# Will this change to a Trainium2 kernel pass its check?

The kernel runs 3 model parts in a row (bertb, ebf, cerebras) on the 8 cores of one Trainium2 chip. It is written with Tile and Bass and kept as a source tree under src/, which a build step joins into one file. The check builds it, runs it in the instruction-level simulator with the race detector on, and compares the outputs with a reference. The source before the change passes.

## The change

~~~diff
--- a/src/bertb/load.py
+++ b/src/bertb/load.py
@@ -8,9 +8,10 @@
     for key in ("b_q", "b_k", "b_v"):
         heads += [(key, i(key)[0:128], 128), (key + " c", i(key)[128:192], 64)]
     plain = [(key, i(key)[:], 128) for key in ("b_o", "g_a", "b_a", "b_up", "b_down", "g_m", "b_m")]
-    vec = Vectors(w, "b", w.arena.ring(7), heads + plain)
+    return Vectors(w, "b", heads + plain)
+def turn_vectors(w, vec):
+    vec.turn(w.arena.ring(7))
     vec.scaled("b_q scaled", "b_q", 2, SCALE)
-    return vec
 def start(w):
     x = w.ins["bertb_x"]
     raw = w.arena.tile("b.xn", [128, TOKENS // 128, 128 * BLOCKS])
--- a/src/cerebras/attention.py
+++ b/src/cerebras/attention.py
@@ -12,8 +12,8 @@
         lambda h, t: queries[:, h, :],
         lambda h: keys[:, h, :],
         lambda h, kt: values[:, kt, 128 * h:128 * (h + 1)],
+        lambda h, t: mask[:],
         done,
-        lambda h, t: mask[:],
     )
     return mix_t
 
--- a/src/cerebras/load.py
+++ b/src/cerebras/load.py
@@ -7,7 +7,7 @@
 def vectors(w):
     i = lambda key: w.ins["cerebras_" + key]
     keys = ("b_q", "b_k", "b_v", "g_a", "b_a", "b_o", "g_m", "b_m", "b_up", "b_down")
-    return Vectors(w, "c", w.arena.ring(7), [(key, i(key)[:], 128) for key in keys])
+    return Vectors(w, "c", [(key, i(key)[:], 128) for key in keys])
 def mask(w):
     p = np.arange(QUERIES)
     table = np.zeros((2, QUERIES, TOKENS), mybir.dt.np(BF16))
--- a/src/common/attend.py
+++ b/src/common/attend.py
@@ -1,46 +1,56 @@
-from src.common.linear import add_out, chain, copy_out
-from src.common.world import Act, Alu, Axis, BF16, F32
-def unit(w, cfg, rings, t, h, q, k, v, mix, bias=None):
-    nc, name, m, keys = w.nc, cfg.name, cfg.tile, cfg.keys
-    turn = t * cfg.heads + h
-    scores = rings["s"].tile([128, keys])
-    for lo in range(0, keys, 512):
-        hi = min(lo + 512, keys)
-        nc.tensor.matmul(scores[:m, lo:hi], q, k[:, lo:hi], start=True, stop=True)
-    stat = w.arena.tile(name + ".stat", [128, 4], F32, copy=turn % 4)
-    if bias is None:
-        source = scores[:m, :]
-        nc.vector.tensor_reduce(stat[:m, 0:1], source, Axis.X, Alu.max, negate=True)
-    else:
-        shifted = w.arena.tile(name + ".s", [128, keys], F32, copy=turn % 2)
-        source = shifted[:m, :]
-        nc.vector.tensor_tensor_reduce(source, scores[:m, :], bias, 1.0, -3.0e38, Alu.add, Alu.max, stat[:m, 1:2])
+from src.common.linear import chain, copy_out
+from src.common.world import Act, Alu, BF16, F32
+class Units:
+    def __init__(self, w, cfg, rings, q, k, v, bias, done):
+        self.w, self.cfg, self.rings = w, cfg, rings
+        self.q, self.k, self.v, self.bias, self.done = q, k, v, bias, done
+        self.p, self.pt, self.stat = {}, {}, {}
+    def tile(self, name, shape, dtype, copies, u):
+        return self.w.arena.tile(f"{self.cfg.name}.{name}", shape, dtype, copy=u % copies)
+    def scores(self, u):
+        cfg, nc, m = self.cfg, self.w.nc, self.cfg.tile
+        t, h = divmod(u, cfg.heads)
+        s = self.rings["s"].tile([128, cfg.keys])
+        for lo in range(0, cfg.keys, 512):
+            hi = min(lo + 512, cfg.keys)
+            nc.tensor.matmul(s[:m, lo:hi], self.q(h, t), self.k(h)[:, lo:hi], start=True, stop=True)
+        stat = self.stat[u] = self.tile("stat", [128, 4], F32, 4, u)
+        shifted = self.tile("s", [128, cfg.keys], F32, 2, u)
+        nc.vector.tensor_tensor_reduce(shifted[:m, :], s[:m, :], self.bias(h, t), 1.0, -3.0e38, Alu.add, Alu.max, stat[:m, 1:2])
         nc.vector.tensor_scalar(stat[:m, 0:1], stat[:m, 1:2], -1.0, None, Alu.mult)
-    p = w.arena.tile(name + ".p", [128, keys], copy=turn % 2)
-    nc.scalar.activation(p[:m, :], source, Act.Exp, bias=stat[:m, 0:1], accum_out=stat[:m, 2:3])
-    nc.vector.reciprocal(stat[:m, 3:4], stat[:m, 2:3])
-    tiles = keys // 128
-    pt = w.arena.tile(name + ".pt", [128, tiles, m], copy=turn % 2)
-    for lo in range(0, tiles, cfg.turn):
-        n = min(cfg.turn, tiles - lo)
-        turned = rings["t"].tile([128, n, m], BF16)
-        for i in range(n):
-            c = 128 * (lo + i)
-            nc.tensor.transpose(turned[:, i, :], p[:m, c:c + 128], w.identity[:m, :m])
-        copy_out(w, pt[:, lo:lo + n, :], turned[:])
-    out = rings["o"].tile([128, cfg.dim])
-    chain(nc, out[:m, :], [(pt[:, kt, :], v(kt)) for kt in range(tiles)])
-    nc.vector.tensor_scalar(mix, out[:m, :], stat[:m, 3:4], None, Alu.mult)
-def attend(w, cfg, rings, q, k, v, done, bias=None):
-    for t in range(cfg.tiles):
-        mix = w.arena.tile(cfg.name + ".mix", [128, cfg.heads * cfg.dim], copy=t % 2)
-        for h in range(cfg.heads):
-            view = mix[:cfg.tile, cfg.dim * h:cfg.dim * (h + 1)]
-            unit(w, cfg, rings, t, h, q(h, t), k(h), lambda kt: v(h, kt), view, bias and bias(h, t))
-        blocks = cfg.heads * cfg.dim // cfg.block
-        turned = rings["t"].tile([128, blocks, cfg.tile], BF16)
-        for b in range(blocks):
-            rows = mix[:cfg.tile, cfg.block * b:cfg.block * (b + 1)]
-            w.nc.tensor.transpose(turned[:cfg.block, b, :], rows, w.identity[:cfg.tile, :cfg.tile])
-        done(t, turned)
+        p = self.p[u] = self.tile("p", [128, cfg.keys], BF16, 2, u)
+        nc.scalar.activation(p[:m, :], shifted[:m, :], Act.Exp, bias=stat[:m, 0:1], accum_out=stat[:m, 2:3])
+    def turn(self, u):
+        cfg, nc, m = self.cfg, self.w.nc, self.cfg.tile
+        tiles = cfg.keys // 128
+        pt = self.pt[u] = self.tile("pt", [128, tiles, m], BF16, 2, u)
+        turned = self.rings["t"].tile([128, tiles, m], BF16)
+        for i in range(tiles):
+            nc.tensor.transpose(turned[:, i, :], self.p[u][:m, 128 * i:128 * (i + 1)], self.w.identity[:m, :m])
+        nc.vector.reciprocal(self.stat[u][:m, 3:4], self.stat[u][:m, 2:3])
+        copy_out(self.w, pt[:], turned[:])
+    def mix(self, u):
+        cfg, nc, m = self.cfg, self.w.nc, self.cfg.tile
+        t, h = divmod(u, cfg.heads)
+        if h == 0:
+            self.mixed = self.tile("mix", [128, cfg.heads * cfg.dim], BF16, 2, t)
+        out = self.rings["o"].tile([128, cfg.dim])
+        chain(nc, out[:m, :], [(self.pt[u][:, kt, :], self.v(h, kt)) for kt in range(cfg.keys // 128)])
+        nc.vector.tensor_scalar(self.mixed[:m, cfg.dim * h:cfg.dim * (h + 1)], out[:m, :], self.stat[u][:m, 3:4], None, Alu.mult)
+        if h == cfg.heads - 1:
+            blocks = cfg.heads * cfg.dim // cfg.block
+            turned = self.rings["t"].tile([128, blocks, m], BF16)
+            for b in range(blocks):
+                rows = self.mixed[:m, cfg.block * b:cfg.block * (b + 1)]
+                nc.tensor.transpose(turned[:cfg.block, b, :], rows, self.w.identity[:m, :m])
+            self.done(t, turned)
+def attend(w, cfg, rings, q, k, v, bias, done):
+    units, n = Units(w, cfg, rings, q, k, v, bias, done), cfg.tiles * cfg.heads
+    for step in range(n + 2):
+        if step < n:
+            units.scores(step)
+        if 1 <= step <= n:
+            units.turn(step - 1)
+        if step >= 2:
+            units.mix(step - 2)
 
--- a/src/common/exchange.py
+++ b/src/common/exchange.py
@@ -3,13 +3,13 @@
 from src.common.world import ALL, CORES
 POOL, SP = mybir.EngineType.Pool, mybir.EngineType.SP
 ARMS = 128
-def push(w, out, in_, **pattern):
+def push(w, out, in_, hold=False, **pattern):
     with w.tc.collective(replica_groups=ALL, shared_outs=[out], sems=1) as cc:
         (landed,) = cc.sems
         inc = cc.remote_dma_broadcast_einops(out, in_, remote_sem=landed, **pattern)
-        cc.wait_inc(landed, inc, acquire=[out])
+        cc.wait_inc(landed, inc, acquire=[out], block_collective=hold)
 def gather(w, every, mine):
-    push(w, every, mine, repeat="R p f -> S p R f")
+    push(w, every, mine, hold=True, repeat="R p f -> S p R f")
 class ToFirst:
     def __init__(self, w, every):
         self.w, self.every = w, every
--- a/src/common/vectors.py
+++ b/src/common/vectors.py
@@ -1,30 +1,28 @@
 from src.common.world import Alu, BF16, F32
 SPARE = 8
 class Vectors:
-    def __init__(self, w, name, ring, specs):
-        nc, self.first = w.nc, {}
-        rows = sum(v.shape[0] // width for _, v, width in specs)
-        self.w, self.free = w, rows
+    def __init__(self, w, name, specs):
+        self.w, self.name, self.first, self.stages = w, name, {}, []
+        rows = 0
+        for group in _groups(specs):
+            used = sum(n for *_, n in group)
+            stage = w.arena.tile(name + ".rows", [128, 128], copy=len(self.stages) % 2)
+            if any(width < 128 for _, _, width, _ in group):
+                w.nc.vector.memset(stage[:used, :], 0.0)
+            at = 0
+            for key, v, width, n in group:
+                w.nc.gpsimd.dma_start(out=stage[at:at + n, :width], in_=v.rearrange("(n p) -> n p", p=width))
+                self.first[key] = rows + at
+                at += n
+            self.stages.append((stage, rows, used))
+            rows += used
+        self.free = rows
         self.columns = w.arena.tile(name + ".vec", [128, rows + SPARE], F32)
-        base, group = 0, []
-        for spec in [*specs, None]:
-            n = spec[1].shape[0] // spec[2] if spec else 0
-            if spec is None or sum(g[3] for g in group) + n > 128:
-                used = sum(g[3] for g in group)
-                stage = w.arena.tile(name + ".rows", [128, 128], copy=base // 128 % 2)
-                if any(g[2] < 128 for g in group):
-                    nc.vector.memset(stage[:used, :], 0.0)
-                at = 0
-                for key, v, width, m in group:
-                    nc.gpsimd.dma_start(out=stage[at:at + m, :width], in_=v.rearrange("(n p) -> n p", p=width))
-                    self.first[key] = base + at
-                    at += m
-                turned = ring.tile([128, used], BF16)
-                nc.tensor.transpose(turned[:], stage[:used, :], w.identity[:used, :used])
-                nc.vector.tensor_copy(self.columns[:, base:base + used], turned[:])
-                base, group = base + used, []
-            if spec:
-                group.append((*spec, n))
+    def turn(self, ring):
+        for stage, base, used in self.stages:
+            turned = ring.tile([128, used], BF16)
+            self.w.nc.tensor.transpose(turned[:], stage[:used, :], self.w.identity[:used, :used])
+            self.w.nc.vector.tensor_copy(self.columns[:, base:base + used], turned[:])
     def scaled(self, key, source, n, factor):
         a, b = self.first[source], self.free
         self.w.nc.vector.tensor_scalar(self.columns[:, b:b + n], self.columns[:, a:a + n], factor, None, Alu.mult)
@@ -32,4 +30,14 @@
     def col(self, key, k=0, low=0, high=128):
         c = self.first[key] + k
         return self.columns[low:high, c:c + 1]
+def _groups(specs):
+    groups, used = [[]], 0
+    for key, v, width in specs:
+        n = v.shape[0] // width
+        if used + n > 128:
+            groups.append([])
+            used = 0
+        groups[-1].append((key, v, width, n))
+        used += n
+    return groups
 
--- a/src/ebf/attention.py
+++ b/src/ebf/attention.py
@@ -15,8 +15,8 @@
         lambda h, t: queries[h][:, m * t:m * (t + 1)],
         lambda h: keys[h],
         lambda h, kt: values[:, kt, 64 * h:64 * (h + 1)],
+        lambda h, t: bias[:, t, h, :],
         done,
-        lambda h, t: bias[:, t, h, :],
     )
     push(w, recv[:], mix_t[:], rearrange="R p c (S j) -> S p R c j")
     return recv
--- a/src/ebf/load.py
+++ b/src/ebf/load.py
@@ -12,7 +12,7 @@
     specs.append(("b_v", i("b_v")[:], 96))
     specs += [(key, i(key)[:], 128) for key in (*SIX, "b_in", "g_s", "b_s", "b_mup")]
     specs += [(key, i(key).rearrange("j n -> (j n)"), 128) for key in ("taps", "merge_taps")]
-    return Vectors(w, "e", w.arena.ring(7), specs)
+    return Vectors(w, "e", specs)
 def mask(w):
     table = np.ones((8, SEGMENTS, SPAN), mybir.dt.np(BF16))
     table[0, 0, :REACH] = 0
--- a/src/schedule.py
+++ b/src/schedule.py
@@ -46,6 +46,9 @@
     consts.make(w)
     b_vec = b_load.vectors(w)
     x_t = b_load.turn(w, x)
+    b_load.turn_vectors(w, b_vec)
+    e_vec = e_load.vectors(w)
+    c_vec = c_load.vectors(w)
     shifted = e_load.shifted_bias(w)
     mask = e_load.mask(w)
     causal = c_load.mask(w)
@@ -64,8 +67,8 @@
         maxima.step()
     own = b_qkv.own_tokens(w, x_t)
     recv = b_attention.attention(w, heads, b_vec, maxima)
-    e_vec = e_load.vectors(w)
-    c_vec = c_load.vectors(w)
+    e_vec.turn(w.arena.ring(2))
+    c_vec.turn(w.arena.ring(2))
     x1 = b_proj.proj(w, recv, own, b_vec)
     w.table(GELU)
     w.stream.advance("b.up")
@@ -78,9 +81,9 @@
     x = y[:, :, 64:160]
     w.stream.advance("e.in")
     mine, every = e_hand_in.start(w, x)
-    sent = b_out.send(w, y)
     ha, hg = e_hand_in.finish(w, mine, every, e_vec)
     w.stream.advance("e.qkv")
+    sent = b_out.send(w, y)
     q, k, v = e_qkv.qkv(w, ha, e_vec)
     w.stream.advance("e.att")
     recv = e_attention.attention(w, q, k, v, w.stream["e.bias"], e_vec)
~~~

## Review

In which order does the schedule issue the vector loads?

~~~text
$ cat -n src/schedule.py | sed -n '1,80p'
1	from contextlib import ExitStack
2	from concourse import mybir
3	from src.bertb import attention as b_attention
4	from src.bertb import ffn as b_ffn
5	from src.bertb import load as b_load
6	from src.bertb import out as b_out
7	from src.bertb import plan as b_plan
8	from src.bertb import proj as b_proj
9	from src.bertb import qkv as b_qkv
10	from src.bertb.config import KEY_TILES
11	from src.cerebras import attention as c_attention
12	from src.cerebras import ffn as c_ffn
13	from src.cerebras import hand_in as c_hand_in
14	from src.cerebras import load as c_load
15	from src.cerebras import out as c_out
16	from src.cerebras import plan as c_plan
17	from src.cerebras import proj as c_proj
18	from src.cerebras import qkv as c_qkv
19	from src.common import consts
20	from src.common.arena import Arena
21	from src.common.stream import Stream
22	from src.common.world import EXP, GELU, World
23	from src.ebf import attention as e_attention
24	from src.ebf import gate as e_gate
25	from src.ebf import hand_in as e_hand_in
26	from src.ebf import load as e_load
27	from src.ebf import merge as e_merge
28	from src.ebf import mlp as e_mlp
29	from src.ebf import out as e_out
30	from src.ebf import plan as e_plan
31	from src.ebf import proj as e_proj
32	from src.ebf import qkv as e_qkv
33	from src.ebf.config import MERGE_TAPS, NEAR, SEGMENTS, TAPS, WIDE
34	PE, ACT, DVE = mybir.EngineType.PE, mybir.EngineType.Activation, mybir.EngineType.DVE
35	def run(tc, ins, outs):
36	    with ExitStack() as stack:
37	        w = World(tc, ins, outs)
38	        w.arena = Arena(w, stack, [*consts.ITEMS, *b_plan.ITEMS, *e_plan.ITEMS, *c_plan.ITEMS])
39	        w.stream = Stream(w, [*b_plan.LOADS, *e_plan.LOADS, *c_plan.LOADS])
40	        with tc.manual_schedule(engines={PE, ACT, DVE}):
41	            layers(w)
42	def layers(w):
43	    x = b_load.start(w)
44	    w.table(EXP)
45	    w.stream.advance("b.in")
46	    consts.make(w)
47	    b_vec = b_load.vectors(w)
48	    x_t = b_load.turn(w, x)
49	    shifted = e_load.shifted_bias(w)
50	    mask = e_load.mask(w)
51	    causal = c_load.mask(w)
52	    w.stream.advance("b.qkv")
53	    e_load.position_bias(w, shifted)
54	    w.stream.advance("b.qkv 2")
55	    heads = b_qkv.Heads(w, x_t, b_vec)
56	    heads.keys(0)
57	    heads.queries(0)
58	    maxima = b_attention.Maxima(w, heads)
59	    for part in (heads.keys, heads.queries):
60	        part(1)
61	        maxima.step()
62	    for t in range(KEY_TILES):
63	        heads.values(t)
64	        maxima.step()
65	    own = b_qkv.own_tokens(w, x_t)
66	    recv = b_attention.attention(w, heads, b_vec, maxima)
67	    e_vec = e_load.vectors(w)
68	    c_vec = c_load.vectors(w)
69	    x1 = b_proj.proj(w, recv, own, b_vec)
70	    w.table(GELU)
71	    w.stream.advance("b.up")
72	    diag = e_load.diagonals(w, e_vec, "e.diag", "taps", TAPS)
73	    hid = b_ffn.up(w, x1, b_vec)
74	    w.table(EXP)
75	    w.stream.advance("b.down")
76	    diag3 = e_load.diagonals(w, e_vec, "e.diag3", "merge_taps", MERGE_TAPS)
77	    y = b_ffn.down(w, hid, x1, b_vec)
78	    x = y[:, :, 64:160]
79	    w.stream.advance("e.in")
80	    mine, every = e_hand_in.start(w, x)
~~~

How does the arena place a tile, what is a copy, and how does ring(n) give PSUM banks to its callers?

~~~text
$ cat -n src/common/arena.py | sed -n '1,56p'
1	from dataclasses import dataclass
2	from src.common.steps import index
3	from src.common.world import BF16, F32
4	SBUF_BYTES = 206 * 1024
5	BANK = 2048
6	ALIGN = 64
7	@dataclass
8	class Item:
9	    name: str
10	    size: int
11	    first: str
12	    last: str
13	    copies: int = 1
14	    offset: int = -1
15	    def bytes(self):
16	        return -(-self.size // ALIGN) * ALIGN * self.copies
17	    def meets(self, other):
18	        return index(self.first) <= index(other.last) and index(other.first) <= index(self.last)
19	def layout(items):
20	    placed = []
21	    for item in sorted(items, key=lambda i: (-i.bytes(), index(i.first))):
22	        at = 0
23	        for other in sorted((o for o in placed if o.meets(item)), key=lambda o: o.offset):
24	            if at + item.bytes() <= other.offset:
25	                break
26	            at = max(at, other.offset + other.bytes())
27	        item.offset = at
28	        assert at + item.bytes() <= SBUF_BYTES, f"no room for {item.name}: {at + item.bytes()}"
29	        placed.append(item)
30	    return {item.name: item for item in placed}
31	class Arena:
32	    def __init__(self, world, stack, items):
33	        self.items = layout(items)
34	        assert len(self.items) == len(items)
35	        self.pool = stack.enter_context(world.tc.sbuf_pool(name="arena", bufs=1))
36	        self.banks = stack.enter_context(world.tc.psum_pool(name="banks", bufs=1))
37	        self.made = 0
38	    def tile(self, name, shape, dtype=BF16, copy=0):
39	        item = self.items[name]
40	        size = 4 if dtype == F32 else 2
41	        for n in shape[1:]:
42	            size *= n
43	        assert size <= item.size and copy < item.copies, (name, size, item.size)
44	        self.made += 1
45	        step = -(-item.size // ALIGN) * ALIGN
46	        return self.pool.tile(shape, dtype, offset=item.offset + copy * step, name=f"{name.replace('.', '_')}_{self.made}")
47	    def ring(self, *starts):
48	        return Ring(self, starts)
49	class Ring:
50	    def __init__(self, arena, starts):
51	        self.arena, self.starts, self.turn = arena, starts, 0
52	    def tile(self, shape, dtype=F32):
53	        start = self.starts[self.turn % len(self.starts)]
54	        self.turn += 1
55	        self.arena.made += 1
56	        return self.arena.banks.tile(shape, dtype, offset=start * BANK, name=f"bank{start}_{self.arena.made}")
~~~

The arena keeps items whose step intervals meet on separate bytes and lets others share bytes, so intervals bear on placement. Which steps and sizes do the Item entries of e.rows, e.vec, c.rows and c.vec declare?

~~~text
$ grep -rnE 'Item\(' src
src/ebf/plan.py:15:    Item("e.rows", 256, "b.in", "b.proj", 2),
src/ebf/plan.py:16:    Item("e.vec", 1024, "b.in", "e.mlp"),
src/ebf/plan.py:17:    Item("e.mask", 240, "b.in", "e.proj"),
src/ebf/plan.py:18:    Item("e.diag", 21504, "b.up", "e.gate"),
src/ebf/plan.py:19:    Item("e.diag3", 9216, "b.down", "e.merge"),
src/ebf/plan.py:20:    Item("e.bias", 18432, "b.qkv", "e.att"),
src/ebf/plan.py:21:    Item("e.mine", 1152, "e.in", "e.in"),
src/ebf/plan.py:22:    Item("e1.sq", 1152, "e.in", "e.in"),
src/ebf/plan.py:23:    Item("e1.rstd", 384, "e.in", "e.in"),
src/ebf/plan.py:24:    Item("e.every", 9216, "b.down", "e.in"),
src/ebf/plan.py:25:    Item("e.ha", 9240, "e.in", "e.qkv"),
src/ebf/plan.py:26:    Item("e.halo", 288, "e.in", "e.in"),
src/ebf/plan.py:27:    Item("e.hg", 1440, "e.in", "e.gate"),
src/ebf/plan.py:28:    Item("e.q", 816, "e.qkv", "e.att", 3),
src/ebf/plan.py:29:    Item("e.k", 1536, "e.qkv", "e.att", 3),
src/ebf/plan.py:30:    Item("e.v", 2304, "e.qkv", "e.att"),
src/ebf/plan.py:31:    Item("e.s", 3072, "e.att", "e.att", 2),
src/ebf/plan.py:32:    Item("e.p", 1536, "e.att", "e.att", 2),
src/ebf/plan.py:33:    Item("e.pt", 1224, "e.att", "e.att", 2),
src/ebf/plan.py:34:    Item("e.stat", 16, "e.att", "e.att", 4),
src/ebf/plan.py:35:    Item("e.mix", 384, "e.att", "e.att", 2),
src/ebf/plan.py:36:    Item("e.mixT", 1632, "e.att", "e.proj"),
src/ebf/plan.py:37:    Item("e.recv", 1632, "e.att", "e.proj"),
src/ebf/plan.py:38:    Item("e.both", 2880, "e.gate", "e.gate", 2),
src/ebf/plan.py:39:    Item("e2.sq", 2880, "e.gate", "e.gate"),
src/ebf/plan.py:40:    Item("e2.rstd", 480, "e.gate", "e.gate"),
src/ebf/plan.py:41:    Item("e.prod", 2448, "e.gate", "e.gate"),
src/ebf/plan.py:42:    Item("e.pair", 2448, "e.gate", "e.merge"),
src/ebf/plan.py:43:    Item("e.merged", 2304, "e.merge", "e.merge"),
src/ebf/plan.py:44:    Item("e.x2", 1152, "e.merge", "e.mlp"),
src/ebf/plan.py:45:    Item("e.h2", 1152, "e.mlp", "e.mlp"),
src/ebf/plan.py:46:    Item("e3.sq", 1152, "e.mlp", "e.mlp"),
src/ebf/plan.py:47:    Item("e3.rstd", 384, "e.mlp", "e.mlp"),
src/ebf/plan.py:48:    Item("e.hid", 2304, "e.mlp", "e.mlp"),
src/ebf/plan.py:49:    Item("e.y", 1152, "e.mlp", "c.proj"),
src/ebf/plan.py:50:    Item("e.all", 12288, "c.in", "c.att"),
src/common/stream.py:24:        return Item(self.name, self.blocks() * self.columns * 2, self.first, self.last)
src/common/consts.py:7:ITEMS = [Item(name, size, STEPS[0], STEPS[-1]) for name, size in SIZES.items()]
src/cerebras/plan.py:12:    Item("c.rows", 256, "b.in", "b.proj", 2),
src/cerebras/plan.py:13:    Item("c.vec", 512, "b.in", "c.down"),
(95 lines in all)
~~~

The item intervals are compared through index from steps.py. What is the order of the steps?

~~~text
$ cat -n src/common/steps.py | sed -n '1,7p'
1	STEPS = (
2	    "b.in", "b.qkv", "b.att", "b.proj", "b.up", "b.down",
3	    "e.in", "e.qkv", "e.att", "e.gate", "e.proj", "e.merge", "e.mlp",
4	    "c.in", "c.qkv", "c.att", "c.proj", "c.up", "c.down",
5	)
6	def index(step):
7	    return STEPS.index(step)
~~~

Steps run b.in, b.qkv, b.att, b.proj; e.rows and c.rows are reserved from b.in to b.proj with 2 copies, so early loads lie inside their interval. Staging more than 2 groups before turn would reuse a copy: which specs does ebf/load.py give, and which tiles does it make?

~~~text
$ cat -n src/ebf/load.py | sed -n '1,52p'
1	import numpy as np
2	from concourse import bass, mybir
3	from src.common.vectors import Vectors
4	from src.common.world import Alu, BF16, at
5	from src.ebf.config import PIECE, REACH, SEGMENTS, SPAN, TOKENS, WIDE
6	SIX = ("g_a", "b_a", "b_o", "g_g", "b_g", "b_out", "b_merge", "g_m", "b_m", "b_mdown")
7	def vectors(w):
8	    i = lambda key: w.ins["ebf_" + key]
9	    specs = []
10	    for key in ("b_q", "b_k"):
11	        specs += [(key + "ab", i(key)[0:128], 128), (key + "c", i(key)[128:192], 64)]
12	    specs.append(("b_v", i("b_v")[:], 96))
13	    specs += [(key, i(key)[:], 128) for key in (*SIX, "b_in", "g_s", "b_s", "b_mup")]
14	    specs += [(key, i(key).rearrange("j n -> (j n)"), 128) for key in ("taps", "merge_taps")]
15	    return Vectors(w, "e", w.arena.ring(7), specs)
16	def mask(w):
17	    table = np.ones((8, SEGMENTS, SPAN), mybir.dt.np(BF16))
18	    table[0, 0, :REACH] = 0
19	    table[7, SEGMENTS - 1, -REACH:] = 0
20	    source = w.nc.inline_tensor(table.reshape(8, SEGMENTS * SPAN), name="e_mask_table")
21	    out = w.arena.tile("e.mask", [128, SEGMENTS * SPAN])
22	    row = source[at(w.rank(w.nc.gpsimd), 1), :].flatten()
23	    w.nc.gpsimd.dma_start(out=out[:], in_=row.partition_broadcast(128))
24	    return out
25	def shifted_bias(w):
26	    nc = w.nc
27	    n = 2 * TOKENS - 1
28	    padded = nc.dram_tensor("e_bias_rows", [3, n + 2], BF16)
29	    shifted = nc.dram_tensor("e_bias_shifted", [3, n + 2 - PIECE], BF16)
30	    zero = w.arena.tile("e.rows", [128, 128])
31	    nc.vector.memset(zero[:3, :2], 0.0)
32	    nc.gpsimd.dma_start(out=padded[:, 0:n + 2:n + 1], in_=zero[:3, 0:2])
33	    nc.gpsimd.dma_start(out=padded[:, 1:n + 1], in_=w.ins["ebf_pos_bias"][:, :])
34	    nc.gpsimd.dma_start(out=shifted[:, :], in_=padded[:, at(PIECE - w.half(nc.gpsimd) * PIECE, n + 2 - PIECE)])
35	    return shifted
36	def _rows(shifted, x, n):
37	    return bass.AP(tensor=shifted[0:1, x:x + 1].tensor, offset=x, ap=[[1, n], [shifted.shape[1], 3], [1, TOKENS]])
38	def position_bias(w, shifted):
39	    out, copies = w.arena.tile("e.bias", [102, 4, 3, TOKENS]), []
40	    for r in range(8):
41	        for s in range(SEGMENTS):
42	            low = 51 * (r % 2) + PIECE * s
43	            x = 753 - PIECE - 256 * s - 32 * r
44	            n = PIECE - 1
45	            copies.append((out[low:low + n, r // 2, :, :], _rows(shifted, x, n)))
46	            copies.append((out[low + n:low + n + 1, r // 2, :, :], _rows(shifted, x + n, 1)))
47	    w.stream.put("e.bias", out, copies)
48	def diagonals(w, vec, name, key, taps):
49	    out = w.arena.tile(name, [128, taps * WIDE, 128])
50	    for n in range(taps * WIDE):
51	        w.nc.vector.tensor_scalar(out[:, n, :], w.identity[:], vec.col(key, n), None, Alu.mult)
52	    return out
~~~

Attend now turns all key tiles into one PSUM tile of tiles times m values, against 2048 bytes in arena.py line 5. What are keys and tile in the config of ebf?

~~~text
$ cat -n src/ebf/config.py | sed -n '1,16p'
1	NAME = "e"
2	TOKENS, WIDTH, GATE = 768, 768, 3072
3	BLOCKS, WIDE, GATE_BLOCKS = 6, 12, 24
4	SEGMENTS, OWN = 3, 96
5	REACH, SPAN = 4, 40
6	NEAR = 34
7	TAPS, MERGE_TAPS = 7, 3
8	PIECE = 17
9	QUERIES = 8 * SEGMENTS * PIECE
10	PAD = 1
11	class Attention:
12	    name, heads, dim, keys = NAME, 3, 64, TOKENS
13	    tile, tiles = 102, 4
14	    turn = 6
15	    block = 96
16	    scale = 0.125
~~~

src/ebf/load.py line 30 makes a tile on e.rows, the item that vectors.py stages on; the change stages e_vec before that and turns it after attention. Do the pages in docs say what happens when a tile is used after another tile was placed on its bytes, and how a slot wait can deadlock?

~~~text
$ grep -rnE 'offset=|release|deadlock|overlap' docs
(library or docs, not printed)
~~~

Docs pointed to programming-models/02-tile.md, line 48 on, for tiles with offsets. When two offset tiles share bytes, what waits does Tile add and what comes of reading the earlier one late?

~~~text
$ cat -n docs/trainium-docs/programming-models/02-tile.md | sed -n '24,84p'
(library or docs, not printed)
~~~

Line 48 of 02-tile.md says that the first write of a tile placed with offset= waits for the last use of tiles written before it on those bytes: the zero memset of load.py line 31 would wait for e_vec.turn. schedule.py line 40 puts PE, ACT and DVE under manual_schedule. Where do the docs state what order that call fixes on an engine?

~~~text
$ grep -rnE manual_schedule docs/trainium-docs/programming-models/02-tile.md
(library or docs, not printed)
~~~

Inside the region, each engine listed in the call keeps the written order (02-tile.md 184). Does bertb attention make PE wait on DVE work written after the zero memset?

~~~text
$ cat -n src/bertb/attention.py | sed -n '1,80p'
1	from src.bertb.config import CHUNKS, DIM, HALF, HEADS, KEY_TILES, QUERY_TILES
2	from src.common.exchange import push
3	from src.common.world import Act, Alu, Axis, BF16, F32
4	class Maxima:
5	    def __init__(self, w, heads):
6	        self.w, self.heads, self.ring = w, heads, w.arena.ring(0, 1, 2)
7	        self.todo = [(h, t, c) for h in range(HEADS) for t in range(QUERY_TILES) for c in range(len(CHUNKS))]
8	        self.rows = 0
9	        self.unit = 0
10	    def step(self):
11	        if not self.todo:
12	            return
13	        nc, (h, t, c) = self.w.nc, self.todo.pop(0)
14	        a, b = CHUNKS[c]
15	        if c == 0:
16	            self.low = self.w.arena.tile("b.low", [128, len(CHUNKS)], F32, copy=self.unit % 4)
17	            self.unit += 1
18	            if t == 0:
19	                self.top = self.w.arena.tile("b.top", [128, QUERY_TILES], copy=h)
20	        s = self.ring.tile([128, b - a])
21	        nc.tensor.matmul(s[:], self.heads.q[h][:, 128 * t:128 * (t + 1)], self.heads.k[h][:, a:b], start=True, stop=True)
22	        nc.vector.tensor_reduce(self.low[:, c:c + 1], s[:], Axis.X, Alu.max, negate=True)
23	        if c == len(CHUNKS) - 1:
24	            nc.vector.tensor_reduce(self.top[:, t:t + 1], self.low[:], Axis.X, Alu.min)
25	            if t == QUERY_TILES - 1:
26	                self._row(h)
27	    def _row(self, h):
28	        nc = self.w.nc
29	        row = self.ring.tile([1, HALF], BF16)
30	        for t in range(QUERY_TILES):
31	            nc.tensor.transpose(row[:, 128 * t:128 * (t + 1)], self.top[:, t:t + 1], self.w.identity[:])
32	        nc.vector.tensor_copy(self.heads.q[h][DIM:DIM + 1, :], row[:])
33	        self.rows += 1
34	    def head(self, h):
35	        while self.rows <= h:
36	            self.step()
37	def weigh(w, heads, ring, h, kt, turn):
38	    nc = w.nc
39	    s = ring.tile([128, 2, 512])
40	    for i in range(2):
41	        nc.tensor.matmul(s[:, i, :320], heads.k[h][:, 128 * kt:128 * (kt + 1)], heads.q[h][:, 320 * i:320 * (i + 1)], start=True, stop=True)
42	    p = w.arena.tile("b.pt", [128, HALF], copy=turn % 3)
43	    nc.scalar.activation(p[:].rearrange("p (i q) -> p i q", i=2), s[:, :, :320], Act.Exp)
44	    return p
45	def mix_in(w, heads, out, p, h, kt):
46	    for t in range(QUERY_TILES):
47	        w.nc.tensor.matmul(out[:, t, :], p[:, 128 * t:128 * (t + 1)], heads.v[:, kt, h, :],
48	                           start=kt == 0 and t == 0, stop=kt == KEY_TILES - 1, skip_group_check=True)
49	def divide(w, out, mix, h):
50	    recip = w.arena.tile("b.recip", [128, QUERY_TILES], F32, copy=h % 2)
51	    w.nc.vector.reciprocal(recip[:], out[:, :, DIM])
52	    wide = recip[:, :, None].broadcast_to([128, QUERY_TILES, DIM])
53	    w.nc.vector.tensor_tensor(mix[:, :, DIM * h:DIM * (h + 1)], out[:, :, :DIM], wide, Alu.mult)
54	def send(w, mix, part, lo, hi, vec):
55	    n = hi - lo
56	    turned = w.arena.ring(0).tile([128, HALF], BF16) if part == 0 else w.arena.ring(1).tile([128, HALF], BF16)
57	    for t in range(QUERY_TILES):
58	        w.nc.tensor.transpose(turned[:n, 128 * t:128 * (t + 1)], mix[:, t, lo:hi], w.identity[:])
59	    out = w.arena.tile("b.mixT", [n, HALF], copy=part)
60	    w.nc.vector.tensor_scalar(out[:], turned[:n, :], vec.col("b_v", part, 0, n), None, Alu.add)
61	    recv = w.arena.tile("b.recv", [n, 8, HALF // 8], copy=part)
62	    push(w, recv[:], out[:], rearrange="R p (S j) -> S p R j")
63	    return recv
64	def attention(w, heads, vec, maxima):
65	    ring = w.arena.ring(3, 5)
66	    mix = w.arena.tile("b.mix", [128, QUERY_TILES, HEADS * DIM])
67	    received = []
68	    for h in range(HEADS):
69	        maxima.head(h)
70	        out = w.arena.ring(7).tile([128, QUERY_TILES, DIM + 1])
71	        before = None
72	        for kt in range(KEY_TILES):
73	            p = weigh(w, heads, ring, h, kt, KEY_TILES * h + kt)
74	            maxima.step()
75	            if kt % 2:
76	                maxima.step()
77	            if before is not None:
78	                mix_in(w, heads, out, before, h, kt - 1)
79	            before = p
80	        mix_in(w, heads, out, before, h, KEY_TILES - 1)
~~~

The grep finds the docs' text on the manual_schedule region at 02-tile.md line 184. What does it say of a written order that contradicts a wait, and how is that reported?

~~~text
$ cat -n docs/trainium-docs/programming-models/02-tile.md | sed -n '178,212p'
(library or docs, not printed)
~~~

02-tile.md line 206 speaks of a slot that nothing but a later instruction of the same engine would free: there the compile ends with a deadlock message. Here the memset is on DVE and the transpose on PE. Does e.rows close a cycle over the two engines?

## Verdict

1. The change stages e_vec and c_vec before shifted_bias and turns them after b_attention.attention.
2. e.rows lies at one offset per copy (arena.py 46). Staging takes copy 0 for its first group. load.py line 30 then makes zero on e.rows, copy 0, and line 31 writes it with DVE.
3. Before, zero came first; e_vec staged over it after attention, once its DMA of line 32 had read it.
4. Now Tile makes the first write of zero wait for the last use of the earlier stage tile, which is the PE transpose in e_vec.turn.
5. schedule.py line 40 fixes PE and DVE in written order. That transpose stands behind the transposes of bertb attention.py line 58, which read mix; DVE writes mix at line 53, behind the memset of zero. Memset waits for transpose, transpose for earlier PE work, that work for DVE behind the memset: a cycle.
6. Closed: c.rows and e.rows are reserved from b.in to b.proj; e.pt holds 6 x 102 x 2 = 1224 bytes as its item says.
7. Open: the held wait of gather against b_out.send, whose file was not read, the PSUM order of the staggered attend, and the number of e groups (input lengths unread). These weigh less, since the cycle of step 5 stands without them. The build likely reports a deadlock.

Forecast: deadlock.

## The check

~~~text
tile_stack_bertb_ebf_cerebras.py: 41 modules, 1311 lines
E   concourse.bass_interp.DeadlockException: Deadlock detected!
E   Tile c_wk_386_3094 (needed by I-4560, InstRemoteWaitInc from src/common/stream.py:46) is waiting for a slot of tag 'offset=92160 bytes=9216 bufs=1 align_bytes=32' of pool 'arena' (bufs=1); live tiles on the bytes of that tag's free slots: e_win_38_391.
E   Tile c_wq_387_3101 (needed by I-4565, InstRemoteWaitInc from src/common/stream.py:46) is waiting for a slot of tag 'offset=101376 bytes=9216 bufs=1 align_bytes=32' of pool 'arena' (bufs=1); live tiles on the bytes of that tag's free slots: e_win_38_391.
E   Tile c_wdown_393_3188 (needed by I-4585, InstRemoteWaitInc from src/common/stream.py:46) is waiting for a slot of tag 'offset=73728 bytes=18432 bufs=1 align_bytes=32' of pool 'arena' (bufs=1); live tiles on the bytes of that tag's free slots: e_win_38_391.
E   Tile b_recv_180_1000 (needed by I-1002, InstRemoteDMABroadcastHostgenTriggerAnt from src/common/exchange.py:7) is waiting for a slot of tag 'offset=116992 bytes=1280 bufs=1 align_bytes=32' of pool 'arena' (bufs=1); live tiles on the bytes of that tag's free slots: b_xT_10_154.
E   Tile e_wout_228_1488 (needed by I-4540, InstRemoteWaitInc from src/common/stream.py:46) is waiting for a slot of tag 'offset=0 bytes=18432 bufs=1 align_bytes=32' of pool 'arena' (bufs=1); live tiles on the bytes of that tag's free slots: b_wup_32_298.
E   Tile e_rows_27_276 (needed by I-277, InstMemset from src/ebf/load.py:31) is waiting for a slot of tag 'offset=180928 bytes=256 bufs=1 align_bytes=32' of pool 'arena' (bufs=1); all of that tag's slots are held by e_rows_22_239.
E   Tile e_wo_217_1218 (needed by I-4535, InstRemoteWaitInc from src/common/stream.py:46) is waiting for a slot of tag 'offset=150528 bytes=12288 bufs=1 align_bytes=32' of pool 'arena' (bufs=1); live tiles on the bytes of that tag's free slots: b_k_42_404, b_k_43_405, b_k_44_406, b_woc_31_293.
E   Tile bank0_64_534 (needed by I-535, InstMatmult from src/bertb/attention.py:21) is waiting for a slot of tag 'offset=0 bytes=2048 bufs=1 align_bytes=32' of pool 'banks' (bufs=1); all of that tag's slots are held by bank0_56_491.
E   Tile e_ha_244_1743 (needed by I-1744, InstMemset from src/ebf/hand_in.py:14) is waiting for a slot of tag 'offset=36864 bytes=9248 bufs=1 align_bytes=32' of pool 'arena' (bufs=1); live tiles on the bytes of that tag's free slots: b_wdown_33_308.
E   Tile e_q_252_2089 (needed by I-2095, InstMemset from src/ebf/qkv.py:15) is waiting for a slot of tag 'offset=53312 bytes=832 bufs=1 align_bytes=32' of pool 'arena' (bufs=1); live tiles on the bytes of that tag's free slots: b_wdown_33_308.
E   Tile e_q_253_2090 (needed by I-2096, InstMemset from src/ebf/qkv.py:15) is waiting for a slot of tag 'offset=54144 bytes=832 bufs=1 align_bytes=32' of pool 'arena' (bufs=1); live tiles on the bytes of that tag's free slots: b_wdown_33_308.
E   Tile e_q_254_2091 (needed by I-2097, InstMemset from src/ebf/qkv.py:15) is waiting for a slot of tag 'offset=54976 bytes=832 bufs=1 align_bytes=32' of pool 'arena' (bufs=1); live tiles on the bytes of that tag's free slots: b_wdown_33_308.
E   Tile e_k_255_2092 (needed by I-2098, InstMemset from src/ebf/qkv.py:15) is waiting for a slot of tag 'offset=46144 bytes=1536 bufs=1 align_bytes=32' of pool 'arena' (bufs=1); live tiles on the bytes of that tag's free slots: b_wdown_33_308.
E   Tile e_k_256_2093 (needed by I-2099, InstMemset from src/ebf/qkv.py:15) is waiting for a slot of tag 'offset=47680 bytes=1536 bufs=1 align_bytes=32' of pool 'arena' (bufs=1); live tiles on the bytes of that tag's free slots: b_wdown_33_308.
E   Tile e_k_257_2094 (needed by I-2100, InstMemset from src/ebf/qkv.py:15) is waiting for a slot of tag 'offset=49216 bytes=1536 bufs=1 align_bytes=32' of pool 'arena' (bufs=1); live tiles on the bytes of that tag's free slots: b_wdown_33_308.
E   If the tiles on a line above must be live at the same time, raise bufs= for their tag or give some of them another tag.
E   If tiles on the same bytes must be live at the same time, give one of them other bytes, for example with offset= or a larger ring window.
Core 0 deadlocked waiting for tile slot c_wk_386_3094 (space=SB, bytes=1179648, tag=Some("offset=92160 bytes=9216 bufs=1 align_bytes=32_arena_95")) in I-4560
Core 0 deadlocked waiting for tile slot c_wq_387_3101 (space=SB, bytes=1179648, tag=Some("offset=101376 bytes=9216 bufs=1 align_bytes=32_arena_95")) in I-4565
Core 0 deadlocked waiting for tile slot c_wdown_393_3188 (space=SB, bytes=2359296, tag=Some("offset=73728 bytes=18432 bufs=1 align_bytes=32_arena_95")) in I-4585
Core 0 deadlocked waiting for tile slot b_recv_180_1000 (space=SB, bytes=163840, tag=Some("offset=116992 bytes=1280 bufs=1 align_bytes=32_arena_95")) in I-1002
Core 0 deadlocked waiting for tile slot e_wout_228_1488 (space=SB, bytes=2359296, tag=Some("offset=0 bytes=18432 bufs=1 align_bytes=32_arena_95")) in I-4540
Core 0 deadlocked waiting for tile slot e_rows_27_276 (space=SB, bytes=32768, tag=Some("offset=180928 bytes=256 bufs=1 align_bytes=32_arena_95")) in I-277
Core 0 deadlocked waiting for tile slot e_wo_217_1218 (space=SB, bytes=1572864, tag=Some("offset=150528 bytes=12288 bufs=1 align_bytes=32_arena_95")) in I-4535
Core 0 deadlocked waiting for tile slot bank0_64_534 (space=PSUM, bytes=262144, tag=Some("offset=0 bytes=2048 bufs=1 align_bytes=32_banks_98")) in I-535
Core 0 deadlocked waiting for tile slot e_ha_244_1743 (space=SB, bytes=1183744, tag=Some("offset=36864 bytes=9248 bufs=1 align_bytes=32_arena_95")) in I-1744
Core 0 deadlocked waiting for tile slot e_q_252_2089 (space=SB, bytes=106496, tag=Some("offset=53312 bytes=832 bufs=1 align_bytes=32_arena_95")) in I-2095
Core 0 deadlocked waiting for tile slot e_q_253_2090 (space=SB, bytes=106496, tag=Some("offset=54144 bytes=832 bufs=1 align_bytes=32_arena_95")) in I-2096
Core 0 deadlocked waiting for tile slot e_q_254_2091 (space=SB, bytes=106496, tag=Some("offset=54976 bytes=832 bufs=1 align_bytes=32_arena_95")) in I-2097
Core 0 deadlocked waiting for tile slot e_k_255_2092 (space=SB, bytes=196608, tag=Some("offset=46144 bytes=1536 bufs=1 align_bytes=32_arena_95")) in I-2098
Core 0 deadlocked waiting for tile slot e_k_256_2093 (space=SB, bytes=196608, tag=Some("offset=47680 bytes=1536 bufs=1 align_bytes=32_arena_95")) in I-2099
Core 0 deadlocked waiting for tile slot e_k_257_2094 (space=SB, bytes=196608, tag=Some("offset=49216 bytes=1536 bufs=1 align_bytes=32_arena_95")) in I-2100
(cores stuck: [0]; every core's waits and its program are in check.log)
1 failed
~~~

## Finding the cause

The build stops with e_rows_27_276 waiting in I-277, the memset at load.py line 31, on bytes held by e_rows_22_239; this confirms the forecast cycle. Which lines of the changed schedule stand around shifted_bias and e_load.vectors?

~~~text
$ grep -rnE 'vec|shifted|mask|causal|send|finish|stream.advance' src/schedule.py
45:    w.stream.advance("b.in")
47:    b_vec = b_load.vectors(w)
49:    b_load.turn_vectors(w, b_vec)
50:    e_vec = e_load.vectors(w)
51:    c_vec = c_load.vectors(w)
52:    shifted = e_load.shifted_bias(w)
53:    mask = e_load.mask(w)
54:    causal = c_load.mask(w)
55:    w.stream.advance("b.qkv")
56:    e_load.position_bias(w, shifted)
57:    w.stream.advance("b.qkv 2")
58:    heads = b_qkv.Heads(w, x_t, b_vec)
69:    recv = b_attention.attention(w, heads, b_vec, maxima)
70:    e_vec.turn(w.arena.ring(2))
71:    c_vec.turn(w.arena.ring(2))
72:    x1 = b_proj.proj(w, recv, own, b_vec)
74:    w.stream.advance("b.up")
75:    diag = e_load.diagonals(w, e_vec, "e.diag", "taps", TAPS)
76:    hid = b_ffn.up(w, x1, b_vec)
78:    w.stream.advance("b.down")
79:    diag3 = e_load.diagonals(w, e_vec, "e.diag3", "merge_taps", MERGE_TAPS)
80:    y = b_ffn.down(w, hid, x1, b_vec)
82:    w.stream.advance("e.in")
84:    ha, hg = e_hand_in.finish(w, mine, every, e_vec)
85:    w.stream.advance("e.qkv")
86:    sent = b_out.send(w, y)
87:    q, k, v = e_qkv.qkv(w, ha, e_vec)
88:    w.stream.advance("e.att")
89:    recv = e_attention.attention(w, q, k, v, w.stream["e.bias"], e_vec)
91:    w.stream.advance("e.gate")
94:    e_gate.gate(w, hg, diag, mask, e_vec, pair)
95:    w.stream.advance("e.proj")
96:    e_proj.proj(w, recv, mask, e_vec, pair)
97:    w.stream.advance("e.merge")
98:    x2 = e_merge.merge(w, pair, diag3, x, e_vec)
99:    w.stream.advance("e.mlp")
100:    y1 = e_mlp.mlp(w, x2, e_vec)
102:    h, xb = c_hand_in.hand_in(w, y1[:, :, 0:32], c_vec)
103:    sent = e_out.send(w, y1)
104:    q, k, v = c_qkv.qkv(w, h, c_vec)
(43 lines in all)
~~~

b_out.send's file was left unread. What do the lines of bertb/out.py write, send and store?

~~~text
$ grep -rnE . src/bertb/out.py
1:from src.bertb.config import BLOCKS, SEGMENTS
2:from src.common.exchange import ToFirst
3:from src.common.rows import to_rows
4:PARTS = (("A", 0, 128), ("B", 128, 160))
5:def send(w, y):
6:    sent = []
7:    for tag, lo, hi in PARTS:
8:        every = w.arena.tile("b.all" + tag, [hi - lo, 8, 128 * BLOCKS])
9:        to_rows(w, w.arena.ring(0, 1), every[:, 0, :], [y[:, k, lo:hi] for k in range(BLOCKS)])
10:        sent.append(ToFirst(w, every))
11:    return sent
12:def store(w, sent):
13:    out = w.outs[0].rearrange("(s r i) n -> s i r n", s=SEGMENTS, r=8)
14:    for (_, lo, hi), rows in zip(PARTS, sent):
15:        def put(queue):
16:            for s in range(lo // 32, hi // 32):
17:                queue.dma_start(out=out[s], in_=rows.every[32 * s - lo:32 * s - lo + 32, :, :])
18:        rows.store(put)
~~~

The new attend staggers scores, turn and mix. In the changed file, what is the written order of the stages, and which SBUF copy does each need?

~~~text
$ cat -n src/common/attend.py | sed -n '1,56p'
1	from src.common.linear import chain, copy_out
2	from src.common.world import Act, Alu, BF16, F32
3	class Units:
4	    def __init__(self, w, cfg, rings, q, k, v, bias, done):
5	        self.w, self.cfg, self.rings = w, cfg, rings
6	        self.q, self.k, self.v, self.bias, self.done = q, k, v, bias, done
7	        self.p, self.pt, self.stat = {}, {}, {}
8	    def tile(self, name, shape, dtype, copies, u):
9	        return self.w.arena.tile(f"{self.cfg.name}.{name}", shape, dtype, copy=u % copies)
10	    def scores(self, u):
11	        cfg, nc, m = self.cfg, self.w.nc, self.cfg.tile
12	        t, h = divmod(u, cfg.heads)
13	        s = self.rings["s"].tile([128, cfg.keys])
14	        for lo in range(0, cfg.keys, 512):
15	            hi = min(lo + 512, cfg.keys)
16	            nc.tensor.matmul(s[:m, lo:hi], self.q(h, t), self.k(h)[:, lo:hi], start=True, stop=True)
17	        stat = self.stat[u] = self.tile("stat", [128, 4], F32, 4, u)
18	        shifted = self.tile("s", [128, cfg.keys], F32, 2, u)
19	        nc.vector.tensor_tensor_reduce(shifted[:m, :], s[:m, :], self.bias(h, t), 1.0, -3.0e38, Alu.add, Alu.max, stat[:m, 1:2])
20	        nc.vector.tensor_scalar(stat[:m, 0:1], stat[:m, 1:2], -1.0, None, Alu.mult)
21	        p = self.p[u] = self.tile("p", [128, cfg.keys], BF16, 2, u)
22	        nc.scalar.activation(p[:m, :], shifted[:m, :], Act.Exp, bias=stat[:m, 0:1], accum_out=stat[:m, 2:3])
23	    def turn(self, u):
24	        cfg, nc, m = self.cfg, self.w.nc, self.cfg.tile
25	        tiles = cfg.keys // 128
26	        pt = self.pt[u] = self.tile("pt", [128, tiles, m], BF16, 2, u)
27	        turned = self.rings["t"].tile([128, tiles, m], BF16)
28	        for i in range(tiles):
29	            nc.tensor.transpose(turned[:, i, :], self.p[u][:m, 128 * i:128 * (i + 1)], self.w.identity[:m, :m])
30	        nc.vector.reciprocal(self.stat[u][:m, 3:4], self.stat[u][:m, 2:3])
31	        copy_out(self.w, pt[:], turned[:])
32	    def mix(self, u):
33	        cfg, nc, m = self.cfg, self.w.nc, self.cfg.tile
34	        t, h = divmod(u, cfg.heads)
35	        if h == 0:
36	            self.mixed = self.tile("mix", [128, cfg.heads * cfg.dim], BF16, 2, t)
37	        out = self.rings["o"].tile([128, cfg.dim])
38	        chain(nc, out[:m, :], [(self.pt[u][:, kt, :], self.v(h, kt)) for kt in range(cfg.keys // 128)])
39	        nc.vector.tensor_scalar(self.mixed[:m, cfg.dim * h:cfg.dim * (h + 1)], out[:m, :], self.stat[u][:m, 3:4], None, Alu.mult)
40	        if h == cfg.heads - 1:
41	            blocks = cfg.heads * cfg.dim // cfg.block
42	            turned = self.rings["t"].tile([128, blocks, m], BF16)
43	            for b in range(blocks):
44	                rows = self.mixed[:m, cfg.block * b:cfg.block * (b + 1)]
45	                nc.tensor.transpose(turned[:cfg.block, b, :], rows, self.w.identity[:m, :m])
46	            self.done(t, turned)
47	def attend(w, cfg, rings, q, k, v, bias, done):
48	    units, n = Units(w, cfg, rings, q, k, v, bias, done), cfg.tiles * cfg.heads
49	    for step in range(n + 2):
50	        if step < n:
51	            units.scores(step)
52	        if 1 <= step <= n:
53	            units.turn(step - 1)
54	        if step >= 2:
55	            units.mix(step - 2)
~~~

The order around the e_vec turn and the bertb projection uses PSUM bank 2 after attention. How does the changed vectors.py stage and turn its groups?

~~~text
$ cat -n src/common/vectors.py | sed -n '1,43p'
1	from src.common.world import Alu, BF16, F32
2	SPARE = 8
3	class Vectors:
4	    def __init__(self, w, name, specs):
5	        self.w, self.name, self.first, self.stages = w, name, {}, []
6	        rows = 0
7	        for group in _groups(specs):
8	            used = sum(n for *_, n in group)
9	            stage = w.arena.tile(name + ".rows", [128, 128], copy=len(self.stages) % 2)
10	            if any(width < 128 for _, _, width, _ in group):
11	                w.nc.vector.memset(stage[:used, :], 0.0)
12	            at = 0
13	            for key, v, width, n in group:
14	                w.nc.gpsimd.dma_start(out=stage[at:at + n, :width], in_=v.rearrange("(n p) -> n p", p=width))
15	                self.first[key] = rows + at
16	                at += n
17	            self.stages.append((stage, rows, used))
18	            rows += used
19	        self.free = rows
20	        self.columns = w.arena.tile(name + ".vec", [128, rows + SPARE], F32)
21	    def turn(self, ring):
22	        for stage, base, used in self.stages:
23	            turned = ring.tile([128, used], BF16)
24	            self.w.nc.tensor.transpose(turned[:], stage[:used, :], self.w.identity[:used, :used])
25	            self.w.nc.vector.tensor_copy(self.columns[:, base:base + used], turned[:])
26	    def scaled(self, key, source, n, factor):
27	        a, b = self.first[source], self.free
28	        self.w.nc.vector.tensor_scalar(self.columns[:, b:b + n], self.columns[:, a:a + n], factor, None, Alu.mult)
29	        self.first[key], self.free = b, b + n
30	    def col(self, key, k=0, low=0, high=128):
31	        c = self.first[key] + k
32	        return self.columns[low:high, c:c + 1]
33	def _groups(specs):
34	    groups, used = [[]], 0
35	    for key, v, width in specs:
36	        n = v.shape[0] // width
37	        if used + n > 128:
38	            groups.append([])
39	            used = 0
40	        groups[-1].append((key, v, width, n))
41	        used += n
42	    return groups
~~~

The changed schedule makes e_vec at line 50 and shifted_bias at line 52, while e_vec turns at line 70; vectors.py line 9 takes e.rows copy 0 for the first group. Does making the zero tile first, so that it is read before the stage takes its bytes, let the build order everything?

The message names e_rows_27_276, needed by the memset I-277 at src/ebf/load.py line 31, waiting for bytes held by e_rows_22_239. The holder is the first stage of e_vec, made at vectors.py line 9 with copy 0, and the waiter is zero at load.py line 30, also copy 0. The stage frees its bytes at the transpose of vectors.py line 24, which schedule.py line 70 issues after attention. PE reaches it behind attention's matmuls and transposes, and those need DVE reads and writes written behind the memset, such as bertb attention.py lines 22 and 53. DVE stands at the memset, so neither engine moves; the matmul I-535 waiting for bank0 shows it. The added line 50 of schedule.py, ahead of shifted_bias at line 52, set it off.

~~~diff
--- a/src/schedule.py
+++ b/src/schedule.py
@@ -47,9 +47,9 @@
     b_vec = b_load.vectors(w)
     x_t = b_load.turn(w, x)
     b_load.turn_vectors(w, b_vec)
+    shifted = e_load.shifted_bias(w)
     e_vec = e_load.vectors(w)
     c_vec = c_load.vectors(w)
-    shifted = e_load.shifted_bias(w)
     mask = e_load.mask(w)
     causal = c_load.mask(w)
     w.stream.advance("b.qkv")
~~~

The build likely orders the kernel: zero is released by its DMA at load.py line 32, then e_vec stages on the same bytes and keeps them until its turn after attention. The run likely passes; the held wait of gather and the later b_out.send are the parts least certain.

~~~text
tile_stack_bertb_ebf_cerebras.py: 41 modules, 1311 lines
Relative error of output 0 in the simulator: 5.174e-03
Relative error of output 1 in the simulator: 7.061e-03
Relative error of output 2 in the simulator: 7.553e-03
1 passed
~~~

The fix was run again with one part left out at a time (lines of the changed kernel):
- src/schedule.py:50: needed; without it: E   NameError: name 'shifted' is not defined
- src/schedule.py:52: needed; without it: E   ValueError: Tensor name 'e_bias_rows' already used (TensorDebugInfo(tensor_name='e_bias_rows', format='NC', shape=VecI64([3, 1537])))

## Why

The changed schedule.py made e_vec before shifted_bias, so e_vec's first stage on e.rows, copy 0, came before the tile zero of src/ebf/load.py line 30 on the same bytes. By 02-tile.md, the first write of a tile placed with offset= waits for the last use of tiles written earlier on its bytes. Here the DVE memset of zero waited for the PE transpose in Vectors.turn, issued after attention. PE and DVE are listed for manual_schedule in schedule.py line 40, and that transpose stood behind attention work needing DVE work written after the memset. The build named e_rows_27_276 waiting on e_rows_22_239; moving only shifted_bias ahead of both vector loads passed.

In these runs, zero written behind an e.rows stage whose transpose came after attention failed; zero written before that stage held, also in the source before the change.

Read before the verdict: src/schedule.py:1-80, src/common/arena.py:1-56, src/common/steps.py:1-7, src/ebf/load.py:1-52, src/ebf/config.py:1-16, docs/trainium-docs/programming-models/02-tile.md:24-84, src/bertb/attention.py:1-80, docs/trainium-docs/programming-models/02-tile.md:178-212.
